# Will this change to a Trainium2 kernel pass its check?

The kernel runs 3 model parts in a row (gemma1b, dsv2, olmo1) on the 8 cores of one Trainium2 chip. It is written with Tile and Bass and kept as a source tree under src/, which a build step joins into one file. The check builds it, runs it in the instruction-level simulator with the race detector on, and compares the outputs with a reference. The source before the change passes.

## The change

~~~diff
--- a/src/common/kit.py
+++ b/src/common/kit.py
@@ -7,6 +7,7 @@
 from src.common.stream import Stream
 BF = mybir.dt.bfloat16
 F32 = mybir.dt.float32
+I32 = mybir.dt.int32
 ALU = mybir.AluOpType
 ACT = mybir.ActivationFunctionType
 X = mybir.AxisListType.X
--- a/src/common/stream.py
+++ b/src/common/stream.py
@@ -1,6 +1,8 @@
 from src.common.lanes import Mark
 def tiles(dram, k0, k1, p=128):
     return dram[p * k0 : p * k1, :].rearrange("(k p) c -> p k c", p=p)
+def columns(total, each):
+    return [slice(c, min(c + each, total)) for c in range(0, total, each)]
 class Stream:
     def __init__(self, k, depth=16):
         self.k, self.depth, self.count = k, depth, 0
--- a/src/dsv2/inputs.py
+++ b/src/dsv2/inputs.py
@@ -1,8 +1,8 @@
 import concourse.bass as bass
 from src.common.consts import Batch
 from src.common.kit import BF
-from src.common.stream import tiles
-from src.dsv2.config import FF, HIDDEN, PAD
+from src.common.stream import columns, tiles
+from src.dsv2.config import D, FF, HIDDEN, PAD
 def load_small(k):
     batch = Batch(k, k.pool, "dsv2_small")
     for name in ("cos", "sin"):
@@ -15,17 +15,18 @@
 def load_tiles(k, name, k0, k1, after=()):
     out = {"w_q": "d_wq_raw", "w_lift": "d_lift", "w_o": "d_wo"}[name]
     k.m.setdefault(("loaded", out), []).append(k.stream.load(k.sb[out][:, k0:k1, :], tiles(k.ins[f"dsv2_{name}"], k0, k1), after))
-def load_up(k, name, k0, k1, after):
-    out = k.sb[f"d_{name}"][:, FF * k0 : FF * k1].rearrange("p (k c) -> p k c", c=FF)
-    k.m.setdefault(f"d_{name}", []).append(k.stream.load(out, tiles(k.ins[f"dsv2_w_{name}"], k0, k1), after))
+def load_up(k, name, c, after):
+    out, c = k.sb[f"d_{name}"][:, 0 : FF * 16].rearrange("p (k c) -> p k c", c=FF), columns(FF, FF // 2)[c]
+    for k0 in (0, 8):
+        src = tiles(k.ins[f"dsv2_w_{name}"], k0, k0 + 8)[:, :, c]
+        k.m.setdefault(f"d_{name}", []).append(k.stream.load(out[:, k0 : k0 + 8, c], src, after))
 def pad(k, after):
     k.pool.wait(after)
     for name in ("d_gate", "d_up"):
         k.m["d_pad"] = k.pool.done(k.nc.gpsimd.memset(k.sb[name][:, 16 * FF : 16 * FF + PAD], 0.0))
-def load_down(k, k0, k1, after):
-    down, n, full = k.ins["dsv2_w_down"], HIDDEN[-1][1], min(k1, 5)
-    if k0 < full:
-        k.m.setdefault("d_down", []).append(k.stream.load(k.sb["d_down"][:, k0:full, :], tiles(down, k0, full), after))
-    if k1 == 6:
-        k.m.setdefault("d_down", []).append(k.stream.load(k.sb["d_down"][0:n, 5, :], down[640:684, :], after))
+def load_down(k, after):
+    down, n = k.ins["dsv2_w_down"], HIDDEN[-1][1]
+    for c in columns(D, 256):
+        k.m.setdefault("d_down", []).append(k.stream.load(k.sb["d_down"][:, 0:5, c], tiles(down, 0, 5)[:, :, c], after))
+    k.m["d_down"].append(k.stream.load(k.sb["d_down"][0:n, 5, :], down[640:684, :], after))
 
--- a/src/dsv2/lift.py
+++ b/src/dsv2/lift.py
@@ -2,7 +2,7 @@
 from src.common.norms import column_sums
 from src.common.ops import activate, mm, rsqrt, tt
 def _latents(k, g, j):
-    return k.sb[f"kvT{g}"][:, 0, 128 * j : 128 * j + 128]
+    return k.sb[f"kvT{g}"][:, 128 * j : 128 * j + 128]
 def latent_squares(k, g):
     k.m["lat_sq", g] = []
     for j in range(4):
--- a/src/dsv2/mlp.py
+++ b/src/dsv2/mlp.py
@@ -5,7 +5,7 @@
     (_, n), (h, c0), h0 = GROUPS[g], half(g), HIDDEN[j][0]
     k.pe.wait(k.m["d_pad"], k.m[w], k.m["xg", h], k.banks.free[bank])
     for kt in range(16):
-        t = mm(k, k.banks.acc(bank, 128, n), k.sb[w][:, FF * kt + h0 : FF * kt + h0 + 128], k.sb[f"xg{h}"][:, kt // 2, kt % 2, c0 : c0 + n],
+        t = mm(k, k.banks.acc(bank, 128, n), k.sb[w][:, FF * kt + h0 : FF * kt + h0 + 128], k.sb[f"xg{h}"][:, kt // 2, 128 * (kt % 2) + c0 : 128 * (kt % 2) + c0 + n],
                kt == 0, kt == 15, mark=kt == 15)
     return t
 def up_tile(k, g, j, banks):
@@ -36,16 +36,17 @@
     lane.wait(t)
     out = src[:, 4 * quad : 4 * quad + 4, i, :]
     e = k.banks.free[bank] = act_copy(k, out, y) if on_act else copy(k.dve, out, y)
-    if quad == 0:
-        k.m["d_y first", g] = e
-    else:
-        k.m["d_y", g, i] = k.exchange.scatter(sb[f"d_y_dst{g}"][:, :, i, :], src[:, :, i, :], "R p S t -> S p R t", after=[k.m["d_y first", g], e])
-def finish(k, g, i, bank):
+    k.m["d_y part", g, i, quad] = e
+    if i and quad:
+        parts = [k.m["d_y part", g, a, b] for a in (0, 1) for b in (0, 1)]
+        k.m["d_y", g] = k.exchange.scatter(sb[f"d_y_dst{g}"][:], src[:], "R p S i t -> S p R i t", after=parts)
+def finish(k, g, bank):
     sb, (c0, n) = k.sb, GROUPS[g]
-    y = k.banks.acc(bank, 128, n)
-    k.pe.wait(k.m["d_y", g, i], k.banks.free[bank])
+    y = k.banks.acc(bank, 128, 2 * n)
+    k.pe.wait(k.m["d_y", g], k.banks.free[bank])
     for r in range(8):
-        t = mm(k, y, k.c["ident"], sb[f"d_y_dst{g}"][:, r, i, :], r == 0, r == 7, mark=r == 7)
+        t = mm(k, y, k.c["ident"], sb[f"d_y_dst{g}"][:, r, :, :], r == 0, r == 7, mark=r == 7)
     k.dve.wait(t)
-    k.m["y1b", g, i] = k.banks.free[bank] = tt(k.dve, sb["y1b"][:, i, c0 : c0 + n], y, sb["x2"][:, i, c0 : c0 + n], ALU.add)
+    cols, y = slice(c0, c0 + n), y.rearrange("p (i t) -> p i t", i=2)
+    k.m["y1b", g] = k.banks.free[bank] = tt(k.dve, sb["y1b"][:, :, cols], y, sb["x2"][:, :, cols], ALU.add)
 
--- a/src/dsv2/out.py
+++ b/src/dsv2/out.py
@@ -1,5 +1,5 @@
 import concourse.bass as bass
-from src.common.kit import ALU, F32, X
+from src.common.kit import ALU, F32, I32, X
 from src.common.norms import over_tokens, squares
 from src.common.ops import copy, mm, rsqrt, tt
 from src.dsv2.config import YT
@@ -17,28 +17,28 @@
     shape = lambda a: a.rearrange("p (r o t) -> p r o t", r=8, o=1)
     dve.wait(k.m["d_out", g], k.m["gains"])
     for m in (0, 1):
-        x = sb[f"yT{g}"][:, :, bass.ds((k.dve_pid * 2 + m) % YT, 1), :]
+        x = sb[f"yr{g}"][:, :, bass.ds((k.dve_pid * 2 + m) % YT, 1), :]
         a = tt(dve, shape(sb["x2"][:, m, _cols(g)]), shape(k.banks.acc(bank, 128, 128, 128 * m)), x, ALU.add)
     k.banks.free[bank] = k.m["x2", g] = a
     dve.wait(a)
-    e = tt(dve, sb["xg_src"][:, g, :, :], sb["x2"][:, :, _cols(g)], over_tokens(k.g["d_m"], 128), ALU.mult)
-    before = [k.m["y0b", 2], k.m["y0_rows", 2].read if g else None]
-    k.m["xg", g] = k.exchange.gather(sb[f"xg{g}"][:], sb["xg_src"][:, g, :, :], "R p m t -> S p R m t", after=[e, *before])
+    e = tt(dve, sb["xg_src"][:, g, 0:256].rearrange("p (m t) -> p m t", m=2), sb["x2"][:, :, _cols(g)], over_tokens(k.g["d_m"], 128), ALU.mult)
+    k.m["xg_src", g] = e
     k.m["x2_sq", g] = squares(k, sb["x2"][:, :, _cols(g)], a, sb["x2_sq"][:, :, _cols(g)])
-def send_sums(k, g, bank):
-    sb, src = k.sb, k.sb.tiny(f"part_src{g}", [128, 1], F32)
-    sb.tiny(f"part{g}", [128, 8, 1], F32)
+def send(k, g, bank):
+    sb = k.sb
     k.pe.wait(k.m["x2_sq", g], k.m["ones"], k.banks.free[bank])
     for m in (0, 1):
         t = mm(k, k.banks.acc(bank, 128, 1), sb["x2_sq"][:, m, _cols(g)], sb["ones"][:, 0:1], m == 0, m == 1, mark=m == 1)
     k.dve.wait(t)
-    a = k.banks.free[bank] = copy(k.dve, src[:], k.banks.acc(bank, 128, 1))
-    k.m["part", g] = k.exchange.gather(sb[f"part{g}"][:], src[:], "R p c -> S p R c", after=[a])
+    a = k.banks.free[bank] = copy(k.dve, sb["xg_src"].bitcast(F32)[:, g, 128:129], k.banks.acc(bank, 128, 1))
+    before = [k.m["y0b", 2], k.m["y0_rows", 2].read if g else None]
+    k.m["xg", g] = k.exchange.gather(sb[f"xg{g}"].bitcast(I32)[:], sb["xg_src"].bitcast(I32)[:, g, :], "R p c -> S p R c", after=[a, k.m["xg_src", g], *before])
 def token_scales(k, g, bank):
     sb = k.sb
     total, scale = sb.tiny(f"x2_total{g}", [128, 1], F32), sb.tiny(f"x2_scale{g}", [128, 1], F32)
-    k.dve.wait(k.m["part", g])
-    a = k.dve.done(k.nc.vector.tensor_reduce(out=total[:], in_=sb[f"part{g}"][:].rearrange("p r c -> p c r"), axis=X, op=ALU.add))
+    k.dve.wait(k.m["xg", g])
+    parts = sb[f"xg{g}"].bitcast(F32)[:, :, 128:129].rearrange("p r c -> p c r")
+    a = k.dve.done(k.nc.vector.tensor_reduce(out=total[:], in_=parts, axis=X, op=ALU.add))
     k.act.wait(a, k.m["eps"])
     a = rsqrt(k, scale[:], scale[:], total[:], 1.0 / 2048, sb["eps"][:])
     k.pe.wait(a, k.m["ident_f"], k.banks.free[bank])
--- a/src/dsv2/plan.py
+++ b/src/dsv2/plan.py
@@ -6,8 +6,9 @@
         ("d_down", [128, 6, 2048], BF))
     row("C", 27264, ("d_wq_raw", [128, 16, 384], BF), ("d_wkv_raw", [128, 16, 192], BF))
     row("A", 0, ("d_gate", [128, 16 * FF + PAD], BF), ("d_up", [128, 16 * FF + PAD], BF))
-    at = row("D", 43712, *((f"yT{h}", [128, 8, 9, 16], BF) for h in (0, 1)), *((f"r{h}", [128, 8, 16], F32) for h in (0, 1)),
-             *((f"kvT{h}", [128, 2, 512], BF) for h in (0, 1)), *((f"kv_src{h}", [128, 2, 64], BF) for h in (0, 1)))
+    at = row("D", 43712, *((f"yr{h}", [128, 8, 11, 16], BF) for h in (0, 1)),
+             *((f"kvT{h}", [128, 512], BF) for h in (0, 1)), *((f"kv_src{h}", [128, 64], BF) for h in (0, 1)),
+             *((f"k_raw{h}", [128, 128], BF) for h in (0, 1)))
     row("D", at, ("qn", [128, 2, 256], BF), ("q_raw", [128, 256], BF), ("q_rot", [128, 256], BF), ("d_t1", [128, 128], F32),
         ("d_t2", [128, 128], F32), ("d_cosT", [128, 256], BF), ("d_sinT", [128, 256], BF), ("d_mix_src", [128, 2, 128], BF),
         ("k_rot", [128, 256], BF), ("kn", [128, 2, 256], BF), ("x2", [128, 2, 256], F32))
@@ -16,8 +17,8 @@
         ("d_probT0", [128, 2, 128], BF), ("d_v", [128, 2, 256], BF), ("d_mix0", [128, 8, 2, 128], BF))
     row("D", 8704, ("lat_sq1", [128, 4, 128], BF), ("lat_r1", [128, 128], F32), ("d_probn1", [128, 2, 256], BF), ("d_probT1", [128, 2, 256], BF))
     row("D", 13312, ("d_mix1", [128, 8, 2, 128], BF))
-    row("D", 17408, ("xg1", [128, 8, 2, 128], BF), ("d_prob1", [128, 2, 256], F32))
-    row("D", 27136, ("xg0", [128, 8, 2, 128], BF), ("xg_src", [128, 2, 2, 128], BF))
+    row("D", 17408, ("xg1", [128, 8, 258], BF), ("d_prob1", [128, 2, 256], F32))
+    row("D", 27136, ("xg0", [128, 8, 258], BF), ("xg_src", [128, 2, 258], BF))
     row("D", 12288, ("x2_sq", [128, 2, 256], BF))
     row("D", 0, ("r2", [128, 256], F32), ("d_a", [128, 6, 128], BF))
     row("D", 3584, ("y1_tok", [128, 2, 256], BF), *((f"d_hid{g}", [128, 6, n], BF) for g, (_, n) in enumerate(GROUPS)), ("y1b", [128, 2, 256], BF))
--- a/src/dsv2/project.py
+++ b/src/dsv2/project.py
@@ -1,33 +1,36 @@
 import concourse.bass as bass
-from src.common.kit import ALU
+from src.common.kit import ALU, F32
 from src.common.ops import mm, tt
 from src.dsv2.config import YT
+def y_of(k, g):
+    return k.sb[f"yr{g}"][:, :, 0:9, :]
+def r_of(k, g):
+    return k.sb[f"yr{g}"].bitcast(F32)[:].rearrange("p r a b -> p r (a b)")[:, :, 72:88]
 def latents(k, g, bank):
-    sb, out, y = k.sb, k.banks.acc(bank, 128, 128), k.sb[f"yT{g}"]
-    k.pe.wait(k.m["yT", g], k.m["d_wkv"], k.banks.free[bank])
-    for part in (0, 1):
-        for kt in range(YT):
-            w = sb["d_wkv"][:, kt, 64 * part : 64 * part + 128]
-            t = mm(k, out[:, 64 * part : 64 * part + 64], w, y[:, bass.ds(k.pe_parity * 4, 4), kt, :], kt == 0, kt == YT - 1, mark=kt == YT - 1)
-    parity = k.dve_pid % 2
-    k.dve.wait(t, k.m["r", g])
-    for part in (0, 1):
-        r, shape = sb[f"r{g}"][:, bass.ds(parity * 4, 4), :], lambda a: a.rearrange("p (a b) -> p a b", a=4)
-        e = tt(k.dve, shape(sb[f"kv_src{g}"][:, part, :]), shape(out[:, 64 * part : 64 * part + 64]), r, ALU.mult)
-    k.banks.free[bank] = e
-    out = sb[f"kvT{g}"][:].rearrange("p f (r t) -> p f r t", r=8)
-    k.m["kvT", g] = k.exchange.gather(out, sb[f"kv_src{g}"][:], "R p f t -> S p f R t", after=[e])
+    sb, out, y = k.sb, k.banks.acc(bank, 128, 192), y_of(k, g)
+    k.pe.wait(k.m["yr", g], k.m["d_wkv"], k.banks.free[bank])
+    for kt in range(YT):
+        mm(k, out[:, 0:64], sb["d_wkv"][:, kt, 0:128], y[:, bass.ds(k.pe_parity * 4, 4), kt, :], kt == 0, kt == YT - 1)
+    for kt in range(YT):
+        t = mm(k, out[:, 64:192], sb["d_wkv"][:, kt, 64:192], y[:, :, kt, :], kt == 0, kt == YT - 1, mark=kt == YT - 1)
+    k.dve.wait(t, k.m["yr", g])
+    quarter = lambda a: a.rearrange("p (a b) -> p a b", a=4)
+    e = tt(k.dve, quarter(sb[f"kv_src{g}"][:]), quarter(out[:, 0:64]), r_of(k, g)[:, bass.ds(k.dve_pid % 2 * 4, 4), :], ALU.mult)
+    k.m["kvT", g] = k.exchange.gather(sb[f"kvT{g}"][:].rearrange("p (r t) -> p r t", r=8), sb[f"kv_src{g}"][:], "R p t -> S p R t", after=[e])
+    every = lambda a: a.rearrange("p (a b) -> p a b", a=8)
+    k.m["k_raw", g] = k.banks.free[bank] = tt(k.dve, every(sb[f"k_raw{g}"][64:128, :]), every(out[64:128, 64:192]), r_of(k, g)[64:128], ALU.mult)
 def _cols(g):
     return slice(128 * g, 128 * g + 128)
 def query_tile(k, g, part, bank):
     sb = k.sb
-    k.pe.wait(k.m["yT", g], k.m["d_wq"], k.banks.free[bank])
+    k.pe.wait(k.m["yr", g], k.m["d_wq"], k.banks.free[bank])
     for kt in range(YT):
-        t = mm(k, k.banks.acc(bank, 128, 128), sb["d_wq"][:, kt, 128 * part : 128 * part + 128], sb[f"yT{g}"][:, :, kt, :],
+        t = mm(k, k.banks.acc(bank, 128, 128), sb["d_wq"][:, kt, 128 * part : 128 * part + 128], y_of(k, g)[:, :, kt, :],
                kt == 0, kt == YT - 1, mark=kt == YT - 1)
-    k.dve.wait(t, k.m["r", g])
+    k.dve.wait(t, k.m["yr", g])
     out = sb["q_raw"][:, _cols(g)] if part == 2 else sb["qn"][:, part, _cols(g)]
-    e = tt(k.dve, out, k.banks.acc(bank, 128, 128), sb[f"r{g}"][:].rearrange("p a b -> p (a b)"), ALU.mult)
+    by_core = lambda a: a.rearrange("p (a b) -> p a b", a=8)
+    e = tt(k.dve, by_core(out), by_core(k.banks.acc(bank, 128, 128)), r_of(k, g), ALU.mult)
     k.m["query", g, part] = k.banks.free[bank] = e
 def _rotate(k, out, raw, ready, bank, g, swap, twice=None):
     sb, dve, acc = k.sb, k.dve, k.banks.acc(bank, 128, 256)
@@ -46,6 +49,6 @@
     k.m["q_rot", g] = _rotate(k, k.sb["q_rot"][:, _cols(g)], k.sb["q_raw"][:, _cols(g)], k.m["query", g, 2], bank, g, k.c["swap64"])
 def rotate_keys(k, g, bank):
     rows = slice(64, 128)
-    raw = k.sb[f"kvT{g}"][rows, 1, 0:128]
-    k.m["k_rot", g] = _rotate(k, k.sb["k_rot"][:, _cols(g)], raw, k.m["kvT", g], bank, g, k.c["swap_twice"][rows, :], k.c["twice"][rows, :])
+    raw = k.sb[f"k_raw{g}"][rows, :]
+    k.m["k_rot", g] = _rotate(k, k.sb["k_rot"][:, _cols(g)], raw, k.m["k_raw", g], bank, g, k.c["swap_twice"][rows, :], k.c["twice"][rows, :])
 
--- a/src/dsv2/rows.py
+++ b/src/dsv2/rows.py
@@ -1,7 +1,7 @@
 from src.common.ops import copy, turn
 def rows(k, tile, bank):
     sb, cols = k.sb, slice(128 * tile, 128 * tile + 128)
-    k.pe.wait([k.m["y1b", g, m] for g in ((0, 1), (2,))[tile] for m in (0, 1)], k.banks.free[bank])
+    k.pe.wait([k.m["y1b", g] for g in ((0, 1), (2,))[tile]], k.banks.free[bank])
     for m in (0, 1):
         t = turn(k, k.banks.turn(bank, 128, 128, 128 * m), sb["y1b"][:, m, cols], k.c["ident"], mark=True)
     k.dve.wait(t)
--- a/src/gemma1b/finish.py
+++ b/src/gemma1b/finish.py
@@ -1,4 +1,4 @@
-from src.common.kit import ALU, F32
+from src.common.kit import ALU, F32, I32
 from src.common.norms import squares, token_scale
 from src.common.ops import act_copy, tt, turn
 from src.gemma1b.config import EACH, KT
@@ -7,27 +7,30 @@
 def start(k, g, bank):
     y, ready = total(k, g, bank)
     k.banks.free[bank] = norm_start(k, g, y, ready, k.g["g_m2"])
+def y0_of(k, g):
+    return k.sb[f"yr_src{g}"][:, 0:9, :]
 def end(k, g, bank):
-    sb, y = k.sb, k.sb[f"y0b{g}"][:]
+    sb, y = k.sb, y0_of(k, g)
     a = norm_end(k, g, bank)
     k.dve.wait(a)
     k.m["y0b", g] = k.m["norm free", g % 2] = tt(k.dve, y, sb[f"yg{g % 2}"][:], sb["x1"][:, :, own(g)], ALU.add)
     if g < 2:
-        k.m["yT", g] = k.exchange.gather(sb[f"yT{g}"][:], y, "R p k t -> S p R k t", after=[k.m["y0b", g]])
         k.m["y0 sq", g] = squares(k, y, k.m["y0b", g], sb[f"nsq{g % 2}"][:])
-def send_scale(k, g, bank):
-    sb, name = k.sb, f"r_src{g}"
+def send(k, g, bank):
+    sb, src = k.sb, k.sb[f"yr_src{g}"]
     ones = [sb["twos"][:] if kt < 7 else sb["ones"][:] for kt in range(KT)]
     ready = [k.m["y0 sq", g], k.m["twos"]]
-    a = k.m["norm free", g % 2] = token_scale(k, sb[f"nsq{g % 2}"][:], ready, sb.tiny(name, [128, EACH], F32)[:], 2048, bank, ones)
-    k.m["r", g] = k.exchange.gather(sb[f"r{g}"][:], sb[name][:], "R p t -> S p R t", after=[a])
+    scale = src.bitcast(F32)[:].rearrange("p a b -> p (a b)")[:, 72:88]
+    a = k.m["norm free", g % 2] = token_scale(k, sb[f"nsq{g % 2}"][:], ready, scale, 2048, bank, ones)
+    k.m["yr", g] = k.exchange.gather(sb[f"yr{g}"].bitcast(I32)[:].rearrange("p r a b -> p r (a b)"), src.bitcast(I32)[:].rearrange("p a b -> p (a b)"),
+                                      "R p f -> S p R f", after=[a, k.m["y0b", g]])
 def rows(k, g, banks):
     sb, done, before = k.sb, [], k.m.get("y0 read")
     k.pe.wait(k.m["y0b", g])
     for b, k0, k1 in ((banks[0], 0, 5), (banks[1], 5, 9)):
         k.pe.wait(k.banks.free[b])
         for kt in range(k0, k1):
-            t = turn(k, k.banks.turn(b, EACH, 128, 128 * (kt - k0)), sb[f"y0b{g}"][:, kt, :], k.c["ident"], mark=kt == k1 - 1)
+            t = turn(k, k.banks.turn(b, EACH, 128, 128 * (kt - k0)), y0_of(k, g)[:, kt, :], k.c["ident"], mark=kt == k1 - 1)
         k.act.wait(t, before)
         e = k.banks.free[b] = act_copy(k, sb["y0_tok"][:, 128 * k0 : 128 * k1], k.banks.turn(b, EACH, 128 * (k1 - k0)))
         done.append(e)
--- a/src/gemma1b/inputs.py
+++ b/src/gemma1b/inputs.py
@@ -1,7 +1,7 @@
 import numpy as np
 import concourse.bass as bass
 from src.common.consts import NEVER, Batch, inline
-from src.common.stream import tiles
+from src.common.stream import columns, tiles
 from src.gemma1b.config import FF, GROUPS, HIDDEN, KT, PAD, WINDOW
 def masks():
     out = []
@@ -24,10 +24,10 @@
     out = k.sb[name][:, FF * k0 : FF * k1].rearrange("p (k c) -> p k c", c=FF)
     k.m.setdefault(name, []).append(k.stream.load(out, tiles(k.ins[f"gemma1b_{name}"], k0, k1), after))
 def load_down(k, k0, k1, after=()):
-    down, n = k.ins["gemma1b_w_down"], HIDDEN[-1][1]
-    full = min(k1, 6)
-    if k0 < full:
-        k.m.setdefault("w_down", []).append(k.stream.load(k.sb["w_down"][:, k0:full, :], tiles(down, k0, full), after))
+    down, n, full = k.ins["gemma1b_w_down"], HIDDEN[-1][1], min(k1, 6)
+    for c in columns(1152, 288):
+        if k0 < full:
+            k.m.setdefault("w_down", []).append(k.stream.load(k.sb["w_down"][:, k0:full, c], tiles(down, k0, full)[:, :, c], after))
     if k1 == 7:
         k.m.setdefault("w_down", []).append(k.stream.load(k.sb["w_down"][0:n, 6, :], down[768:864, :], after))
 def pad(k):
--- a/src/gemma1b/plan.py
+++ b/src/gemma1b/plan.py
@@ -18,7 +18,7 @@
     for slot in (0, 1):
         at = row("D", at, (f"nsq{slot}", [128, KT, EACH], BF), (f"yg{slot}", [128, KT, EACH], F32), (f"x1g{slot}", [128, KT, EACH], F32))
     for g in range(GROUPS):
-        at = row("D", at, (f"h_src{g}", [128, KT, EACH], BF), (f"y0b{g}", [128, KT, EACH], BF))
+        at = row("D", at, (f"h_src{g}", [128, KT, EACH], BF), (f"yr_src{g}", [128, KT + 2, EACH], BF))
     at = row("D", at, ("y0_tok", [16, 1152], BF))
     assert at <= 43712
     for g in range(GROUPS):
--- a/src/olmo1/project.py
+++ b/src/olmo1/project.py
@@ -10,7 +10,7 @@
     k.m["o_rot"] = stt(dve, sb.tiny("o_rot", [128, 128], BF)[:], k.c["swap128"], k.g["sin"], temp[:], ALU.mult, ALU.add)
     k.m["ones_f"] = k.pool.done(k.nc.gpsimd.memset(sb.tiny("ones_f", [128, 1], F32)[:], 1.0))
 def send(k):
-    k.m["y1T"] = k.exchange.gather(k.sb["y1T"][:], k.sb["y1b"][:, :, 0:48], "R p m t -> S p R m t", after=[k.m["y1b", 0, 0], k.m["y1b", 0, 1]])
+    k.m["y1T"] = k.exchange.gather(k.sb["y1T"][:], k.sb["y1b"][:, :, 0:48], "R p m t -> S p R m t", after=[k.m["y1b", 0]])
 def center(k, bank):
     sb, y = k.sb, k.sb["y1T"][:].rearrange("p r m t -> p (r m) t")
     mean, t = column_sums(k, bank, [y[:, j, :] for j in range(16)], sb["over2048"][:], [k.m["y1T"], k.m["over2048"]])
--- a/src/schedule.py
+++ b/src/schedule.py
@@ -68,29 +68,29 @@
     attend.scores(k, 1, 3)
     qkv.values(k, 2)
     turn_x.own_x(k, 6)
+    inputs.load_down(k, 0, 2, k.pe.last)
     attend.turn_probs(k, 0, 4)
     attend.turn_probs(k, 1, 5)
     attend.mix(k, 7)
 def gemma1b_out(k):
     consts.turn_gains(k, 6)
     fold.turn_tables(k, 7)
-    inputs.load_down(k, 0, 3, k.m["mix"])
+    d_inputs.load_kv(k, [k.m["mix"], k.m["kr", "q", 1], k.m["xo"]])
+    for k0 in (0, 8):
+        d_inputs.load_tiles(k, "w_q", k0, k0 + 8)
     out.w_o(k, 0)
     for g in range(3):
         out.residual(k, g, (1, 6, 7)[g], 0)
     act_tables.use(k, "gelu")
 def stream_for_dsv2(k):
     done = [k.m["x1", 2], k.m["y_attn"]]
-    inputs.load_down(k, 3, 7, k.m["hT", 0])
-    d_inputs.load_kv(k, [k.m["kr", "q", 1], k.m["xo"]])
-    for k0 in (0, 8):
-        d_inputs.load_tiles(k, "w_q", k0, k0 + 8)
+    inputs.load_down(k, 2, 7, k.m["hT", 0])
     d_inputs.load_tiles(k, "w_lift", 0, 4)
     d_inputs.load_tiles(k, "w_o", 0, 16)
     d_inputs.pad(k, done)
-    for name in ("gate", "up"):
-        for k0 in (0, 4, 8, 12):
-            d_inputs.load_up(k, name, k0, k0 + 4, done)
+    for half in (0, 1):
+        for name in ("gate", "up"):
+            d_inputs.load_up(k, name, half, done)
 UP = ((0, 2), (1, 3))
 def gemma1b_down(k, g, banks=(0, 1, 2)):
     for c in range(3):
@@ -99,28 +99,25 @@
     up = lambda g, j: mlp.up_tile(k, g, j, UP[j % 2])
     for j in range(7):
         up(0, j)
+        for i in {1: (0, 1), 2: (2, 3), 3: (4, 5), 4: (6, 7), 5: (8,)}.get(j, ()):
+            fold.fold_tile(k, "wkv", i)
+    fold.fold_tile(k, "wq", 0)
     gemma1b_down(k, 0, (4, 5, 6))
-    for i in range(5):
-        fold.fold_tile(k, "wkv", i)
-    up(1, 0), up(1, 1)
-    for i in range(5, 9):
-        fold.fold_tile(k, "wkv", i)
-    up(1, 2)
-    act_tables.use(k, "exp")
+    for j in range(3):
+        up(1, j)
+        fold.fold_tile(k, "wq", 2 * j + 1), fold.fold_tile(k, "wq", 2 * j + 2)
+    act_tables.use(k, "exp")
+    up(1, 3)
     finish.start(k, 0, 7)
-    up(1, 3)
+    up(1, 4)
     finish.end(k, 0, 4)
-    up(1, 4)
-    finish.send_scale(k, 0, 5)
+    up(1, 5)
+    finish.send(k, 0, 5)
     act_tables.use(k, "gelu")
-    fold.fold_tile(k, "wq", 0), fold.fold_tile(k, "wq", 1)
-    up(1, 5)
-    fold.fold_tile(k, "wq", 2), fold.fold_tile(k, "wq", 3)
     up(1, 6)
+    fold.fold_tile(k, "wq", 7), fold.fold_tile(k, "wq", 8)
     act_tables.use(k, "exp")
     gemma1b_down(k, 1)
-    for i in range(4, 9):
-        fold.fold_tile(k, "wq", i)
     fold.fold_lift(k)
 def queries(k, g, banks):
     for part, bank in zip((2, 0, 1), banks):
@@ -130,6 +127,7 @@
     late = lambda j: mlp.late_tile(k, 2, j, UP[j % 2])
     project.latents(k, 0, 4)
     queries(k, 0, (5, 6, 7))
+    project.rotate_keys(k, 0, 4)
     late(0)
     finish.start(k, 1, 4)
     lift.latent_squares(k, 0)
@@ -138,8 +136,7 @@
     lift.keys(k, 0, 0, 6)
     lift.keys(k, 0, 1, 7)
     lift.latent_scales(k, 0, 4)
-    finish.send_scale(k, 1, 5)
-    project.rotate_keys(k, 0, 4)
+    finish.send(k, 1, 5)
     lift.values(k, 0, 5)
     lift.scale_keys(k, 0, 0, 6)
     lift.scale_keys(k, 0, 1, 7)
@@ -154,6 +151,7 @@
     late(5)
     project.latents(k, 1, 4)
     queries(k, 1, (5, 6, 7))
+    project.rotate_keys(k, 1, 4)
     late(6)
     act_tables.use(k, "gelu")
     mlp.late_act(k, 2)
@@ -163,7 +161,6 @@
     lift.keys(k, 1, 0, 6)
     lift.keys(k, 1, 1, 7)
     lift.latent_scales(k, 1, 4)
-    project.rotate_keys(k, 1, 3)
     lift.values(k, 1, 5)
     lift.scale_keys(k, 1, 0, 6)
     lift.scale_keys(k, 1, 1, 7)
@@ -176,15 +173,14 @@
     finish.end(k, 2, 3)
     d_out.residual(k, 0, 4)
     d_attend.turn_probs(k, 1, 0, 5)
+    d_out.send(k, 0, 0)
     d_attend.turn_probs(k, 1, 1, 4)
-    d_out.send_sums(k, 0, 0)
     d_attend.mix(k, 1, 0, 6)
     d_attend.mix(k, 1, 1, 7)
     finish.rows(k, 2, (2, 3))
     o_project.prepare(k)
 def stream_for_olmo1(k):
-    for k0 in (0, 2, 4):
-        d_inputs.load_down(k, k0, k0 + 2, k.m["folded"])
+    d_inputs.load_down(k, k.m["folded"])
     k.m["kT free"] = k.m["up done", 2]
     for c in (0, 1):
         o_inputs.load_keys(k, c, [k.m["query", 1, 1], k.m["down", 2]])
@@ -206,7 +202,7 @@
     d_out.w_o(k, 1, 4)
     d_out.residual(k, 1, 4)
     up(0, 3), up(0, 4)
-    d_out.send_sums(k, 1, 5)
+    d_out.send(k, 1, 5)
     up(0, 5)
     act_tables.use(k, "silu")
     d_mlp.act(k, 0)
@@ -216,8 +212,7 @@
     up(1, 1)
     turn_keys(k, (4, 5), 2, 3)
     up(1, 2)
-    for i in (0, 1):
-        d_mlp.finish(k, 0, i, 6 + i)
+    d_mlp.finish(k, 0, 6)
     o_project.send(k)
     up(1, 3)
     turn_keys(k, (4, 5), 4, 5)
@@ -246,8 +241,7 @@
     o_attend.turn_scores(k, 4, 5, 6)
     up(2, 3)
     o_attend.softmax(k, 5, 6)
-    for i in (0, 1):
-        d_mlp.finish(k, 1, i, 7)
+    d_mlp.finish(k, 1, 7)
     rows.rows(k, 0, 7)
     up(2, 4)
     o_attend.turn_probs(k, 5, 6)
@@ -261,8 +255,7 @@
     down(2, 1, 2, 3)
     for name, arrival in (("y0_rows0", k.m["y0_rows", 0]), ("y0_rows1", k.m["y0_rows", 1]), ("y0_rows2", k.m["y0_rows", 2]), ("y1_all0", k.m["y1_rows", 0])):
         k.finished.output(k.sp, name, arrival)
-    for i in (0, 1):
-        d_mlp.finish(k, 2, i, 6 + i)
+    d_mlp.finish(k, 2, 6)
     rows.rows(k, 1, 5)
 def run(k):
     gemma1b_attention(k)
~~~

## Review

The diff moves tiles in src/dsv2/plan.py: row D at 43712 now holds yr0 and yr1, kvT, kv_src and k_raw, and xg0, xg1 and xg_src grow to 258 columns. Where does each row of that file start and end, and which tiles share bytes with the grown ones?

~~~text
$ cat -n src/dsv2/plan.py | sed -n '1,40p'
1	from src.common.kit import BF, F32
2	from src.dsv2.config import FF, GROUPS, PAD
3	def place(k):
4	    row = k.sb.row
5	    row("C", 0, ("d_wq", [128, 9, 384], BF), ("d_wkv", [128, 9, 192], BF), ("d_lift", [128, 4, 512], BF), ("d_wo", [128, 16, 256], BF),
6	        ("d_down", [128, 6, 2048], BF))
7	    row("C", 27264, ("d_wq_raw", [128, 16, 384], BF), ("d_wkv_raw", [128, 16, 192], BF))
8	    row("A", 0, ("d_gate", [128, 16 * FF + PAD], BF), ("d_up", [128, 16 * FF + PAD], BF))
9	    at = row("D", 43712, *((f"yT{h}", [128, 8, 9, 16], BF) for h in (0, 1)), *((f"r{h}", [128, 8, 16], F32) for h in (0, 1)),
10	             *((f"kvT{h}", [128, 2, 512], BF) for h in (0, 1)), *((f"kv_src{h}", [128, 2, 64], BF) for h in (0, 1)))
11	    row("D", at, ("qn", [128, 2, 256], BF), ("q_raw", [128, 256], BF), ("q_rot", [128, 256], BF), ("d_t1", [128, 128], F32),
12	        ("d_t2", [128, 128], F32), ("d_cosT", [128, 256], BF), ("d_sinT", [128, 256], BF), ("d_mix_src", [128, 2, 128], BF),
13	        ("k_rot", [128, 256], BF), ("kn", [128, 2, 256], BF), ("x2", [128, 2, 256], F32))
14	    row("D", 60096, ("fold", [128, 384], F32))
15	    row("D", 0, ("lat_sq0", [128, 4, 128], BF), ("lat_r0", [128, 128], F32), ("d_prob0", [128, 2, 128], F32), ("d_probn0", [128, 2, 128], BF),
16	        ("d_probT0", [128, 2, 128], BF), ("d_v", [128, 2, 256], BF), ("d_mix0", [128, 8, 2, 128], BF))
17	    row("D", 8704, ("lat_sq1", [128, 4, 128], BF), ("lat_r1", [128, 128], F32), ("d_probn1", [128, 2, 256], BF), ("d_probT1", [128, 2, 256], BF))
18	    row("D", 13312, ("d_mix1", [128, 8, 2, 128], BF))
19	    row("D", 17408, ("xg1", [128, 8, 2, 128], BF), ("d_prob1", [128, 2, 256], F32))
20	    row("D", 27136, ("xg0", [128, 8, 2, 128], BF), ("xg_src", [128, 2, 2, 128], BF))
21	    row("D", 12288, ("x2_sq", [128, 2, 256], BF))
22	    row("D", 0, ("r2", [128, 256], F32), ("d_a", [128, 6, 128], BF))
23	    row("D", 3584, ("y1_tok", [128, 2, 256], BF), *((f"d_hid{g}", [128, 6, n], BF) for g, (_, n) in enumerate(GROUPS)), ("y1b", [128, 2, 256], BF))
24	    row("D", 8704, *((f"d_y_src{g}", [128, 8, 2, n], BF) for g, (_, n) in enumerate(GROUPS)))
25	    row("D", 32768, *((f"d_y_dst{g}", [128, 8, 2, n], BF) for g, (_, n) in enumerate(GROUPS)))
26	    row("B", 24576, ("y1_all0", [128, 8, 256], BF), ("y1_all1", [128, 8, 256], BF))
~~~

The row in the diff gives 8448 bytes (2x2816 + 2x1024 + 2x128 + 2x256) where the old line gave 10240 (4608 + 1024 + 4096 + 512). The second D row therefore starts at 52160, not 53952, and d_prob1 ends at 23584 (17408 + 4128 + 2048). Which other files place tiles, or define row, so that their bytes can meet these?

~~~text
$ grep -rnE 'row\(|def tiny|sb\.tiny\(|assert' src
src/olmo1/project.py:6:    temp = sb.tiny("o_rot_t", [128, 128], F32)
src/olmo1/project.py:10:    k.m["o_rot"] = stt(dve, sb.tiny("o_rot", [128, 128], BF)[:], k.c["swap128"], k.g["sin"], temp[:], ALU.mult, ALU.add)
src/olmo1/project.py:11:    k.m["ones_f"] = k.pool.done(k.nc.gpsimd.memset(sb.tiny("ones_f", [128, 1], F32)[:], 1.0))
src/olmo1/project.py:30:    scale = sb.tiny("o_scale", [128, 48], F32)
src/olmo1/plan.py:4:    row("B", 0, ("o_kT", [128, 96, 128], BF), ("o_w", [128, 16, 768], BF))
src/olmo1/plan.py:5:    row("B", 24576 + 8192, ("y2_all", [48, 8, 256], BF))
src/olmo1/plan.py:6:    row("C", 0, ("o_keys", [128, 2, 16, 128], BF))
src/olmo1/plan.py:7:    at = row("C", 0, ("o_v0", [128, 64, 128], BF), ("y1T", [128, 8, 2, 48], BF), ("o_c", [128, 16, 48], BF), ("o_sq", [128, 16, 48], BF),
src/olmo1/plan.py:9:    assert at <= 22656
src/olmo1/plan.py:10:    row("D", 43712, ("o_v1", [128, 32, 128], BF), ("o_wo", [128, 16, 256], BF))
src/olmo1/plan.py:11:    at = row("D", 40960, ("o_e", [96, 128], F32), ("o_p", [96, 128], BF), ("o_pT", [128, 96], BF), ("o_qk", [128, 4, 48], BF),
src/olmo1/plan.py:13:    assert at <= 43712
src/olmo1/plan.py:14:    row("D", 25600, ("o_cg", [128, 16, 48], BF))
src/olmo1/plan.py:15:    row("D", 31232, ("o_s", [128, 96], F32))
src/olmo1/attend.py:19:    top, e_new, total, w = (sb.tiny(f"o_{n}", [PAIRS, 1], F32) for n in ("top", "e_new", "total", "w_new"))
src/olmo1/out.py:9:    y2 = sb.tiny("y2b", [128, 2, 48], BF)
src/olmo1/out.py:13:    tok = k.sb.tiny("y2_tok", [48, 256], BF)
src/main.py:30:    nc.sync.dma_start(out=outs[1][0:128, :], in_=row("y1_all0"))
src/main.py:31:    nc.sync.dma_start(out=outs[2][:, :], in_=row("y2_all"))
src/main.py:32:    nc.sync.dma_start(out=outs[1][128:256, :], in_=row("y1_all1"))
src/gemma1b/turn_x.py:21:        sb.tiny("x_ssq", [128, 3], F32)
src/gemma1b/turn_x.py:33:    w, r, ew = (sb.tiny(n, [128, 3], F32) for n in ("x_w", "x_r", "x_ew"))
src/gemma1b/plan.py:6:    row("A", 0, ("x_tok", [128, 3, 1152], BF), ("xT", [128, 9, 384], BF), ("w_k", [128, 9, 256], BF), ("w_v", [128, 9, 256], BF),
src/gemma1b/plan.py:8:    row("B", 0, ("w_gate", [128, KT * FF + PAD], BF), ("w_up", [128, KT * FF + PAD], BF), ("w_down", [128, 7, 1152], BF))
src/gemma1b/plan.py:9:    row("C", 22656, ("junk", [128, 3, 1152], BF), ("x48", [48, 1152], BF))
src/gemma1b/plan.py:10:    at = row("D", 0, ("mask", [128, 2, 384], BF), ("cos", [128, 3, 128], BF), ("sin", [128, 3, 128], BF), ("head_gains", [1, 512], BF),
src/gemma1b/plan.py:15:    at = row("D", at, ("mix_src", [128, 8, 2, 24], BF), ("mix", [128, 8, 2, 24], BF), ("cos_q", [128, 2, 128], BF), ("sin_q", [128, 2, 128], BF))
src/gemma1b/plan.py:16:    assert at <= 32768
src/gemma1b/plan.py:17:    at = row("D", 32768, ("xo", [128, KT, OWN], BF), ("x1", [128, KT, OWN], F32))
src/gemma1b/plan.py:19:        at = row("D", at, (f"nsq{slot}", [128, KT, EACH], BF), (f"yg{slot}", [128, KT, EACH], F32), (f"x1g{slot}", [128, KT, EACH], F32))
src/gemma1b/plan.py:21:        at = row("D", at, (f"h_src{g}", [128, KT, EACH], BF), (f"y0b{g}", [128, KT, EACH], BF))
src/gemma1b/plan.py:22:    at = row("D", at, ("y0_tok", [16, 1152], BF))
src/gemma1b/plan.py:23:    assert at <= 43712
src/gemma1b/plan.py:25:        row("D", BLOCK * g, (f"hT{g}", [128, 8, KT, EACH], BF), (f"hid{g}", [128, 7, 128], BF), (f"y_src{g}", [128, 8, KT, EACH], BF),
src/gemma1b/plan.py:27:    row("D", BLOCK * 2 + 2304 + 1792, ("gate2", [128, 7, 128], BF))
src/gemma1b/plan.py:28:    row("D", BLOCK * GROUPS, ("act1", [128, 2, 128], BF))
src/gemma1b/finish.py:22:    a = k.m["norm free", g % 2] = token_scale(k, sb[f"nsq{g % 2}"][:], ready, sb.tiny(name, [128, EACH], F32)[:], 2048, bank, ones)
src/gemma1b/qkv.py:32:        sb.tiny("h_ssq", [128, 5], F32), sb.tiny("h_rr", [128, 5], F32)
src/gemma1b/out.py:15:    sb.tiny("n_scale", [128, OWN], F32)
src/common/arena.py:15:        assert at % 32 == 0 and at + size <= room, (name, zone, at, size, room)
(76 lines in all)
~~~

src/olmo1/plan.py:10 puts o_v1 and o_wo at D 43712, so o_wo ends at 43712 + 8192 + 8192 = 60096. x2 began at 60096 (53952 + 6144) and now begins at 58304 (52160 + 6144), inside o_wo. The hazards are o_wo and o_v1 against the moved D tiles, d_prob1, yr_src, the new exchanges and DMA queues. Where are o_wo, o_v1 and x2 written and read?

~~~text
$ grep -rnE 'o_wo|o_v1|"x2"|o_v\{|load_wo|load_values|load_w_o|wo free|v free' src
src/olmo1/inputs.py:9:def load_values(k, part, after):
src/olmo1/inputs.py:11:    out = k.sb["o_v0"][:, CHUNK * part : CHUNK * part + CHUNK, :] if part < 4 else k.sb["o_v1"][:, CHUNK * (part - 4) : CHUNK * (part - 3), :]
src/olmo1/inputs.py:13:def load_wo(k, after):
src/olmo1/inputs.py:14:    k.m["o_wo"] = k.stream.load(k.sb["o_wo"][:], tiles(k.ins["olmo1_w_o"], 0, 16), after)
src/olmo1/plan.py:10:    row("D", 43712, ("o_v1", [128, 32, 128], BF), ("o_wo", [128, 16, 256], BF))
src/olmo1/attend.py:52:        v = sb["o_v0"][:, pair, :] if pair < 64 else sb["o_v1"][:, pair - 64, :]
src/olmo1/out.py:5:    k.pe.wait(k.m["o_mix"], k.m["o_wo"], k.banks.free[bank])
src/olmo1/out.py:8:            t = mm(k, out[:, m, :], sb["o_wo"][:, j, 128 * m : 128 * m + 128], sb["o_mix"][:, j // 2, j % 2, :], j == 0, j == 15, mark=j == 15)
src/schedule.py:242:        o_inputs.load_values(k, part, [k.m["d_out", 1], k.m["xg", 1], k.m["keys read", 5] if part == 0 else None])
src/schedule.py:243:    o_inputs.load_wo(k, ())
src/dsv2/mlp.py:50:    k.m["y1b", g, i] = k.banks.free[bank] = tt(k.dve, sb["y1b"][:, i, c0 : c0 + n], y, sb["x2"][:, i, c0 : c0 + n], ALU.add)
src/dsv2/plan.py:13:        ("k_rot", [128, 256], BF), ("kn", [128, 2, 256], BF), ("x2", [128, 2, 256], F32))
src/dsv2/out.py:21:        a = tt(dve, shape(sb["x2"][:, m, _cols(g)]), shape(k.banks.acc(bank, 128, 128, 128 * m)), x, ALU.add)
src/dsv2/out.py:22:    k.banks.free[bank] = k.m["x2", g] = a
src/dsv2/out.py:24:    e = tt(dve, sb["xg_src"][:, g, :, :], sb["x2"][:, :, _cols(g)], over_tokens(k.g["d_m"], 128), ALU.mult)
src/dsv2/out.py:27:    k.m["x2_sq", g] = squares(k, sb["x2"][:, :, _cols(g)], a, sb["x2_sq"][:, :, _cols(g)])
~~~

The grep showed src/schedule.py:243 calling o_inputs.load_wo with an empty after, and src/dsv2/mlp.py:50 reading x2 in finish, so the overlap 58304 to 60096 matters. In the order of the schedule, which finish calls stand after line 243, and what stands before it on the load queue?

~~~text
$ cat -n src/schedule.py | sed -n '184,263p'
184	    o_project.prepare(k)
185	def stream_for_olmo1(k):
186	    for k0 in (0, 2, 4):
187	        d_inputs.load_down(k, k0, k0 + 2, k.m["folded"])
188	    k.m["kT free"] = k.m["up done", 2]
189	    for c in (0, 1):
190	        o_inputs.load_keys(k, c, [k.m["query", 1, 1], k.m["down", 2]])
191	    for i in range(3):
192	        for k0 in (0, 8):
193	            o_inputs.load_projection(k, i, k0, k0 + 8, ())
194	def turn_keys(k, banks, *halves):
195	    for n in halves:
196	        o_keys.turn_half(k, n // 2, n % 2, banks[n % 2], n % 2 == 1)
197	        if n % 2 and n // 2 < 4:
198	            o_inputs.load_keys(k, n // 2 + 2, k.m["keys read", n // 2])
199	def dsv2_mlp_and_olmo1(k):
200	    up = lambda g, j: d_mlp.up_tile(k, g, j, UP[j % 2])
201	    def down(g, *quads, banks=(0, 1, 2, 3)):
202	        for n in quads:
203	            d_mlp.down(k, g, n // 2, n % 2, banks[n], n % 2 == 1)
204	    d_out.token_scales(k, 0, 5)
205	    up(0, 0), up(0, 1), up(0, 2)
206	    d_out.w_o(k, 1, 4)
207	    d_out.residual(k, 1, 4)
208	    up(0, 3), up(0, 4)
209	    d_out.send_sums(k, 1, 5)
210	    up(0, 5)
211	    act_tables.use(k, "silu")
212	    d_mlp.act(k, 0)
213	    up(1, 0)
214	    down(0, 0, 1, 2, 3, banks=(4, 5, 6, 7))
215	    turn_keys(k, (4, 5), 0, 1)
216	    up(1, 1)
217	    turn_keys(k, (4, 5), 2, 3)
218	    up(1, 2)
219	    for i in (0, 1):
220	        d_mlp.finish(k, 0, i, 6 + i)
221	    o_project.send(k)
222	    up(1, 3)
223	    turn_keys(k, (4, 5), 4, 5)
224	    up(1, 4)
225	    up(1, 5)
226	    d_mlp.act(k, 1)
227	    act_tables.use(k, "exp")
228	    o_project.center(k, 4)
229	    d_out.token_scales(k, 1, 5)
230	    up(2, 0)
231	    down(1, 0, 1)
232	    for i in range(3):
233	        o_project.project(k, i, 5)
234	    o_project.token_scales(k, 4)
235	    down(1, 2, 3)
236	    turn_keys(k, (6, 7), 6, 7)
237	    o_project.rotate(k, 4, 5)
238	    turn_keys(k, (6, 7), 8, 9)
239	    up(2, 1)
240	    turn_keys(k, (6, 7), 10, 11)
241	    for part in (2, 3, 4, 5, 0, 1):
242	        o_inputs.load_values(k, part, [k.m["d_out", 1], k.m["xg", 1], k.m["keys read", 5] if part == 0 else None])
243	    o_inputs.load_wo(k, ())
244	    o_attend.scores(k, 0, 96, 4)
245	    up(2, 2)
246	    o_attend.turn_scores(k, 4, 5, 6)
247	    up(2, 3)
248	    o_attend.softmax(k, 5, 6)
249	    for i in (0, 1):
250	        d_mlp.finish(k, 1, i, 7)
251	    rows.rows(k, 0, 7)
252	    up(2, 4)
253	    o_attend.turn_probs(k, 5, 6)
254	    o_attend.mix(k, 0, 96, 4)
255	    up(2, 5)
256	    act_tables.use(k, "silu")
257	    d_mlp.act(k, 2)
258	    o_out.w_o(k, 4)
259	    down(2, 0)
260	    o_out.rows(k, 5)
261	    down(2, 1, 2, 3)
262	    for name, arrival in (("y0_rows0", k.m["y0_rows", 0]), ("y0_rows1", k.m["y0_rows", 1]), ("y0_rows2", k.m["y0_rows", 2]), ("y1_all0", k.m["y1_rows", 0])):
263	        k.finished.output(k.sp, name, arrival)
~~~

The schedule at line 243 passes an empty after to load_wo, whose body at src/olmo1/inputs.py:13-14 calls k.stream.load. What does load in src/common/stream.py make a load wait for, on which queue does it go, and how are its marks counted now that the change adds loads?

~~~text
$ cat -n src/common/stream.py | sed -n '1,40p'
1	from src.common.lanes import Mark
2	def tiles(dram, k0, k1, p=128):
3	    return dram[p * k0 : p * k1, :].rearrange("(k p) c -> p k c", p=p)
4	class Stream:
5	    def __init__(self, k, depth=16):
6	        self.k, self.depth, self.count = k, depth, 0
7	        self.ring = [k.tc.alloc_semaphore(f"stream{i}") for i in range(depth)]
8	    def load(self, out, in_, after=()):
9	        sp = self.k.sp
10	        sp.wait(after)
11	        turn, slot = divmod(self.count, self.depth)
12	        self.count += 1
13	        if turn:
14	            sp.wait(Mark(self.ring[slot], 16 * turn))
15	        sp.eng.dma_start(out=out, in_=in_).then_inc(self.ring[slot], 16)
16	        return Mark(self.ring[slot], 16 * (turn + 1))
~~~

In src/schedule.py, finish for groups 1 and 2 stands after line 243. src/common/stream.py:8-15 showed that load waits only for after and for its ring slot, issued through k.sp, so load_wo adds no wait for x2 readers. Does row in src/common/arena.py, found by the placement grep, give fixed bytes without a guard between tiles?

~~~text
$ cat -n src/common/arena.py | sed -n '1,50p'
1	from concourse import mybir
2	BASE = 16512
3	ZONES = {"CONST": (0, 8192), "A": (8192, 46080), "B": (54272, 49152), "C": (103424, 47232), "D": (150656, 62176)}
4	SIZE = {mybir.dt.bfloat16: 2, mybir.dt.float32: 4}
5	class Arena:
6	    def __init__(self, nc):
7	        self.nc, self.tensors, self.tiny_at = nc, {}, ZONES["CONST"][0]
8	        self.used = set()
9	        nc.alloc_sbuf_tensor("arena", [128, sum(size for _, size in ZONES.values()) // 2], mybir.dt.bfloat16)
10	    def put(self, name, shape, dtype, zone, at):
11	        size = SIZE[dtype]
12	        for n in shape[1:]:
13	            size *= n
14	        start, room = ZONES[zone]
15	        assert at % 32 == 0 and at + size <= room, (name, zone, at, size, room)
16	        self.tensors[name] = self.nc.alloc_sbuf_tensor_at(name, list(shape), dtype, offset=BASE + start + at)
17	        return self.tensors[name]
18	    def tiny(self, name, shape, dtype):
19	        size = SIZE[dtype]
20	        for n in shape[1:]:
21	            size *= n
22	        at, self.tiny_at = self.tiny_at, self.tiny_at + (size + 31) // 32 * 32
23	        self.used.add(name)
24	        return self.put(name, shape, dtype, "CONST", at)
25	    def row(self, zone, at, *items):
26	        for name, shape, dtype in items:
27	            size = SIZE[dtype]
28	            for n in shape[1:]:
29	                size *= n
30	            self.put(name, shape, dtype, zone, at)
31	            at += (size + 31) // 32 * 32
32	        return at
33	    def __getitem__(self, name):
34	        self.used.add(name)
35	        return self.tensors[name]
~~~

src/common/arena.py:16 and 25-32 place each tile at a fixed offset with no guard between tiles, so x2 and o_wo truly share 58304 to 60096. Open is which fault is reported when a read of x2 and the o_wo DMA meet: how does the simulator under lib tell a race from a read of bytes that belong to another tensor?

~~~text
$ grep -rnE '[Rr]ace|uninitialized|stale|another tensor|overwritten' lib/concourse
(library or docs, not printed)
~~~

The list from lib/ did not show how the two faults are told apart. The diff merges exchanges and reorders loads, so where are scatter, gather, their counts, pe.last and keys read set?

~~~text
$ grep -rnE 'def (scatter|gather|wait|done|last|free|load_kv|fold_tile|fold_lift|turn_half)|keys read|alloc_semaphore|\.last\b' src
src/olmo1/keys.py:3:def turn_half(k, chunk, part, bank, on_act):
src/olmo1/keys.py:8:    k.m["keys read", chunk] = t
src/schedule.py:58:    inputs.load_up(k, "w_up", 0, 3, k.pe.last)
src/schedule.py:66:    inputs.load_up(k, "w_up", 6, 9, k.pe.last)
src/schedule.py:198:            o_inputs.load_keys(k, n // 2 + 2, k.m["keys read", n // 2])
src/schedule.py:242:        o_inputs.load_values(k, part, [k.m["d_out", 1], k.m["xg", 1], k.m["keys read", 5] if part == 0 else None])
src/common/finished.py:3:        self.k, self.sem = k, k.tc.alloc_semaphore("finished")
src/common/finished.py:7:        sem = self.landed[name] = self.k.tc.alloc_semaphore(f"landed_{name}")
src/common/finished.py:13:    def done(self):
src/common/stream.py:7:        self.ring = [k.tc.alloc_semaphore(f"stream{i}") for i in range(depth)]
src/common/lanes.py:7:        self.sem = tc.alloc_semaphore(f"lane_{name}")
src/common/lanes.py:9:    def done(self, inst):
src/common/lanes.py:12:        self.last = Mark(self.sem, self.count)
src/common/lanes.py:13:        return self.last
src/common/lanes.py:14:    def wait(self, *marks):
src/common/consts.py:26:        self.lane, self.sem, self.count = lane, k.tc.alloc_semaphore(name), 0
src/common/exchange.py:12:        arrived, read = self.k.tc.alloc_semaphore(f"arrived{n}"), self.k.tc.alloc_semaphore(f"read{n}")
src/common/exchange.py:25:    def gather(self, out, in_, word, after=()):
src/common/exchange.py:27:    def scatter(self, out, in_, word, after=()):
src/dsv2/inputs.py:11:def load_kv(k, after=()):
src/dsv2/fold.py:9:def fold_tile(k, what, j):
src/dsv2/fold.py:23:def fold_lift(k):
~~~

The grep pointed to src/common/exchange.py:12-27 for gather and scatter, src/common/lanes.py:9-14 for marks, and src/olmo1/keys.py:8 for keys read. Since the change alters which exchanges exist and in what order, on which engine is an exchange issued, with which semaphores, and can a merged exchange share a count?

~~~text
$ cat -n src/common/exchange.py | sed -n '1,60p'
1	from concourse import mybir
2	from src.common.lanes import Mark
3	F32 = mybir.dt.float32
4	class Exchange:
5	    def __init__(self, k):
6	        self.k, self.sends = k, 0
7	        self.all_read = []
8	    def _send(self, after, out, in_, **word):
9	        pool = self.k.pool
10	        pool.wait(after)
11	        n, self.sends = self.sends, self.sends + 1
12	        arrived, read = self.k.tc.alloc_semaphore(f"arrived{n}"), self.k.tc.alloc_semaphore(f"read{n}")
13	        trigger = pool.eng.remote_dma_broadcast_einops(out, in_, remote_sem=arrived, local_sem=read, **word)
14	        mark = Mark(arrived, trigger.ins.remote_sem_inc())
15	        mark.read = Mark(read, pool.eng.remote_dma_broadcast_local_sem_inc)
16	        mark.ready = after
17	        self.all_read.append(mark.read)
18	        return mark
19	    def prime(self):
20	        sb = self.k.sb
21	        if "prime_src" not in sb.tensors:
22	            self.k.m["prime_src"] = self.k.pool.done(self.k.nc.gpsimd.memset(sb.tiny("prime_src", [128, 2], F32)[:], 0.0))
23	        landing = sb.tiny(f"prime{self.sends}", [128, 8, 2], F32)
24	        self.all_read.append(self.gather(landing[:], sb["prime_src"][:], "R p c -> S p R c", after=[self.k.m["prime_src"]]))
25	    def gather(self, out, in_, word, after=()):
26	        return self._send(after, out, in_, repeat=word)
27	    def scatter(self, out, in_, word, after=()):
28	        return self._send(after, out, in_, rearrange=word)
~~~

src/common/exchange.py:8-18 issues every exchange through k.pool with its own arrived and read semaphores, so merged sends share no count. The remaining question for x2 is what finish waits for before its read: do the lines around src/dsv2/mlp.py:50, and down before them, put any wait between that read and the o_wo load?

~~~text
$ cat -n src/dsv2/mlp.py | sed -n '1,51p'
1	from src.common.kit import ACT, ALU
2	from src.common.ops import act_copy, activate, copy, mm, tt
3	from src.dsv2.config import FF, GROUPS, HIDDEN, half
4	def _product(k, g, j, w, bank):
5	    (_, n), (h, c0), h0 = GROUPS[g], half(g), HIDDEN[j][0]
6	    k.pe.wait(k.m["d_pad"], k.m[w], k.m["xg", h], k.banks.free[bank])
7	    for kt in range(16):
8	        t = mm(k, k.banks.acc(bank, 128, n), k.sb[w][:, FF * kt + h0 : FF * kt + h0 + 128], k.sb[f"xg{h}"][:, kt // 2, kt % 2, c0 : c0 + n],
9	               kt == 0, kt == 15, mark=kt == 15)
10	    return t
11	def up_tile(k, g, j, banks):
12	    sb, (c0, n), size = k.sb, GROUPS[g], HIDDEN[j][1]
13	    for w, bank, out in (("d_gate", banks[0], sb["d_a"]), ("d_up", banks[1], sb[f"d_hid{g}"])):
14	        t = _product(k, g, j, w, bank)
15	        k.dve.wait(t, k.m["r2", half(g)[0]], k.m.get("d_a free"))
16	        k.m["d_ab", g] = k.banks.free[bank] = tt(k.dve, out[0:size, j, 0:n], k.banks.acc(bank, size, n), sb["r2"][0:size, c0 : c0 + n], ALU.mult)
17	def act(k, g):
18	    sb, n, size = k.sb, GROUPS[g][1], HIDDEN[-1][1]
19	    parts = ((slice(0, 128), slice(0, 5)), (slice(0, size), slice(5, 6)))
20	    k.act.wait(k.m["d_ab", g])
21	    for rows, tiles in parts:
22	        s = activate(k, sb["d_a"][rows, tiles, 0:n], sb["d_a"][rows, tiles, 0:n], ACT.Silu)
23	    k.dve.wait(s)
24	    for rows, tiles in parts:
25	        hid = sb[f"d_hid{g}"][rows, tiles, :]
26	        k.m["d_hid", g] = k.m["d_a free"] = tt(k.dve, hid, sb["d_a"][rows, tiles, 0:n], hid, ALU.mult)
27	def down(k, g, i, quad, bank, on_act):
28	    sb, n, src = k.sb, GROUPS[g][1], k.sb[f"d_y_src{g}"]
29	    y = k.banks.acc(bank, 128, 4 * n).rearrange("p (s t) -> p s t", s=4)
30	    k.pe.wait(k.m["d_down"], k.m["d_hid", g], k.banks.free[bank])
31	    for s in range(4):
32	        m = 2 * (4 * quad + s) + i
33	        for j, (_, size) in enumerate(HIDDEN):
34	            t = mm(k, y[:, s, :], sb["d_down"][0:size, j, 128 * m : 128 * m + 128], sb[f"d_hid{g}"][0:size, j, :], j == 0, j == 5, mark=j == 5)
35	    lane = k.act if on_act else k.dve
36	    lane.wait(t)
37	    out = src[:, 4 * quad : 4 * quad + 4, i, :]
38	    e = k.banks.free[bank] = act_copy(k, out, y) if on_act else copy(k.dve, out, y)
39	    if quad == 0:
40	        k.m["d_y first", g] = e
41	    else:
42	        k.m["d_y", g, i] = k.exchange.scatter(sb[f"d_y_dst{g}"][:, :, i, :], src[:, :, i, :], "R p S t -> S p R t", after=[k.m["d_y first", g], e])
43	def finish(k, g, i, bank):
44	    sb, (c0, n) = k.sb, GROUPS[g]
45	    y = k.banks.acc(bank, 128, n)
46	    k.pe.wait(k.m["d_y", g, i], k.banks.free[bank])
47	    for r in range(8):
48	        t = mm(k, y, k.c["ident"], sb[f"d_y_dst{g}"][:, r, i, :], r == 0, r == 7, mark=r == 7)
49	    k.dve.wait(t)
50	    k.m["y1b", g, i] = k.banks.free[bank] = tt(k.dve, sb["y1b"][:, i, c0 : c0 + n], y, sb["x2"][:, i, c0 : c0 + n], ALU.add)
~~~

src/dsv2/mlp.py:46-50 shows finish waiting on d_y, its bank and its own matmul, and nothing about o_wo. Among the other placements are gemma1b rows from the placement grep. Where do yr_src, y0_tok, hT2, y_src2 and gate2 lie against d_prob1 ending at 23584 and the D row at 43712, and who holds C 27264 for the earlier d_wq_raw load?

~~~text
$ cat -n src/gemma1b/plan.py | sed -n '1,30p'
1	from src.common.kit import BF, F32
2	from src.gemma1b.config import EACH, FF, GROUPS, KT, OWN, PAD
3	BLOCK = 8704
4	def place(k):
5	    row = k.sb.row
6	    row("A", 0, ("x_tok", [128, 3, 1152], BF), ("xT", [128, 9, 384], BF), ("w_k", [128, 9, 256], BF), ("w_v", [128, 9, 256], BF),
7	        ("w_q", [128, 9, 256], BF), ("w_o", [128, 8, 1152], BF))
8	    row("B", 0, ("w_gate", [128, KT * FF + PAD], BF), ("w_up", [128, KT * FF + PAD], BF), ("w_down", [128, 7, 1152], BF))
9	    row("C", 22656, ("junk", [128, 3, 1152], BF), ("x48", [48, 1152], BF))
10	    at = row("D", 0, ("mask", [128, 2, 384], BF), ("cos", [128, 3, 128], BF), ("sin", [128, 3, 128], BF), ("head_gains", [1, 512], BF),
11	             ("ck", [128, 3, 256], F32), ("sk", [128, 3, 256], F32), ("cq", [128, 2, 256], F32), ("sq", [128, 2, 256], F32),
12	             ("kT", [128, 2, 384], BF), ("qT", [128, 2, 192], BF), ("v", [128, 3, 256], BF), ("t1", [128, 2, 256], F32),
13	             ("t2", [128, 2, 256], F32), ("kr", [128, 2, 256], BF), ("prob", [128, 2, 384], F32), ("probn", [128, 2, 384], BF),
14	             ("probT", [128, 3, 192], BF))
15	    at = row("D", at, ("mix_src", [128, 8, 2, 24], BF), ("mix", [128, 8, 2, 24], BF), ("cos_q", [128, 2, 128], BF), ("sin_q", [128, 2, 128], BF))
16	    assert at <= 32768
17	    at = row("D", 32768, ("xo", [128, KT, OWN], BF), ("x1", [128, KT, OWN], F32))
18	    for slot in (0, 1):
19	        at = row("D", at, (f"nsq{slot}", [128, KT, EACH], BF), (f"yg{slot}", [128, KT, EACH], F32), (f"x1g{slot}", [128, KT, EACH], F32))
20	    for g in range(GROUPS):
21	        at = row("D", at, (f"h_src{g}", [128, KT, EACH], BF), (f"y0b{g}", [128, KT, EACH], BF))
22	    at = row("D", at, ("y0_tok", [16, 1152], BF))
23	    assert at <= 43712
24	    for g in range(GROUPS):
25	        row("D", BLOCK * g, (f"hT{g}", [128, 8, KT, EACH], BF), (f"hid{g}", [128, 7, 128], BF), (f"y_src{g}", [128, 8, KT, EACH], BF),
26	            (f"y_dst{g}", [128, 8, KT, EACH], BF))
27	    row("D", BLOCK * 2 + 2304 + 1792, ("gate2", [128, 7, 128], BF))
28	    row("D", BLOCK * GROUPS, ("act1", [128, 2, 128], BF))
~~~

src/gemma1b/plan.py:25-27 gives y_src2 as D 21504 to 23808, so d_prob1 still ends inside it; yr_src moves y0_tok by 192 bytes to 40160, ending at 42464, under 43712; junk holds C 22656 to 29568, so the writers of junk remain open. The fold calls also move earlier: which banks, engines and waits does src/dsv2/fold.py use?

~~~text
$ cat -n src/dsv2/fold.py | sed -n '1,40p'
1	from src.common.kit import ALU, BF, F32
2	from src.common.ops import copy, stt, ts, turn
3	def _pairs(out, src, temp):
4	    if out.shape[1] == 192:
5	        return [(out, src, temp)]
6	    by_head = lambda a: a.rearrange("p (h c) -> p h c", h=2)
7	    return [(by_head(out[:, 0:256]), by_head(src)[:, :, 0:128], by_head(temp)[:, :, 0:128]),
8	            (by_head(out[:, 256:384]), by_head(src)[:, :, 128:192], by_head(temp)[:, :, 128:192])]
9	def fold_tile(k, what, j):
10	    sb, dve, g = k.sb, k.dve, k.g["d_a"]
11	    dest, raw, n = sb[f"d_{what}"], sb[f"d_{what}_raw"], {"wkv": 192, "wq": 384}[what]
12	    temp = sb["fold"][:, 0:n]
13	    dve.wait(k.m.get(f"d_{what}_raw"), k.m.get(("loaded", f"d_{what}_raw")), k.m["gains"], k.m.get("folded"))
14	    if j < 7:
15	        a = ts(dve, temp, raw[:, j + 9, :], g[:, j + 9 : j + 10], ALU.mult)
16	        dve.wait(a)
17	    for out, src, t in _pairs(dest[:, j, :], raw[:, j, :], temp):
18	        if j < 7:
19	            a = stt(dve, out, src, g[:, j : j + 1], t, ALU.mult, ALU.add)
20	        else:
21	            a = ts(dve, out, src, g[:, j : j + 1], ALU.mult)
22	    k.m["folded"] = k.m[f"d_{what}"] = a
23	def fold_lift(k):
24	    k.dve.wait(k.m["loaded", "d_lift"], k.m["gains"])
25	    for j in range(4):
26	        k.m["d_lift"] = ts(k.dve, k.sb["d_lift"][:, j, :], k.sb["d_lift"][:, j, :], k.g["d_c"][:, j : j + 1], ALU.mult)
27	def turn_tables(k, bank):
28	    wide = k.sb["fold"][:].bitcast(BF)[:, 0:512].rearrange("p (a b c d) -> p a b c d", a=2, b=2, c=4)
29	    k.pool.wait(k.m["dsv2_small"])
30	    for at, name in enumerate(("cos", "sin")):
31	        for i in (0, 1):
32	            a = copy(k.pool, wide[:, at, i], k.sb[f"d_{name}"][:, i, :].unsqueeze(1).to_broadcast([128, 4, 32]))
33	    k.pe.wait(a, k.banks.free[bank])
34	    for at in (0, 1):
35	        for i in (0, 1):
36	            src = wide[:, at, i].rearrange("p a b -> p (a b)")
37	            t = turn(k, k.banks.turn(bank, 128, 128, 256 * at + 128 * i), src, k.c["ident"], mark=i == 1)
38	    k.act.wait(t)
39	    from_psum = lambda name, at: k.act.done(k.nc.scalar.copy(k.sb[name][:], k.banks.turn(bank, 128, 256, at)))
40	    from_psum("d_cosT", 0)
~~~

src/dsv2/fold.py:9-22 shows fold_tile on k.dve alone, without a bank, waiting for its raw loads, so moving it touches no PSUM. Writers of junk in C against the earlier d_wq_raw load were not read and stay open. The question is whether the overlap of o_wo and x2 is reported as a race between accesses that nothing orders.

## Verdict

1. src/dsv2/plan.py:9-13: the first D row shrinks from 10240 to 8448 bytes, so x2 moves from 60096 (43712+10240+6144) to 58304..60352 (43712+8448+6144).
2. src/olmo1/plan.py:10, unchanged: o_v1 is D 43712..51904 and o_wo 51904..60096. Before, x2 began exactly at the end of o_wo. Now 58304..60096 belongs to both; src/common/arena.py:16 places at fixed offsets without a guard between tiles.
3. src/schedule.py:243 issues load_wo with an empty after; src/common/stream.py:8-15 adds a ring wait alone. Ahead on SP, line 242 waits for d_out 1, xg 1 and keys read 5, none of which follows a finish of group 1 or 2.
4. finish for groups 1 and 2 (after line 243) reads x2 on DVE (src/dsv2/mlp.py:46-50) and waits for d_y, bank and matmul. PE takes the o_wo wait in o_out.w_o, after finish of group 1. Nothing orders the read of group 1 and the DMA write: this weighs most.
5. Closed: exchanges have fresh semaphores (src/common/exchange.py:12); y0_tok ends at 42464, below 43712 (src/gemma1b/plan.py:22-23); d_prob1 ends at 23584, inside y_src2 as before; fold_tile uses DVE without a bank (src/dsv2/fold.py:9-22).
6. Open: writers of junk against the earlier d_wq_raw load, and a likely second symptom, group 2 reading overwritten x2. The race likely comes first.

Forecast: data race.

## The check

~~~text
tile_stack_gemma1b_dsv2_olmo1.py: 42 modules, 1555 lines
E   concourse.bass_interp.WorkerRaceCondition: Worker process crashed during simulation: 8 (exit code 1)
E   Worker 8 raised bass_rust.RaceCondition: Single-core race (core 7)
E   READ(timed_kernel/x2_182) without proper synchronization with prior op WRITE(timed_kernel/o_wo_226) that updates stream4 to 80, but this READ only waited on stream4 >= 64. The prior op is SDMA packets on HWDGE queue of SP (qSPDynamicHW) engines 0,1,2,3,4,5,6,7,8,9,10,11,12,13,14,15 (#68 on engine 0).
E   Prior Instruction I-3617 :  SP DMACopy wait:S[stream4]>=64 out=[dt.bfloat16@timed_kernel/o_wo_226_set:[[4096, 128], [256, 16], [1, 256]]] in=[dt.bfloat16@olmo1_w_o_set:[[1024, 32], [32768, 16], [1, 1024]]] queue=qSPDynamicHW mode=Copy oob_is_err=True cce_op=AluOpType.bypass single_packet=False dst_dge_shape=(262144, 4, 512, 16, 1048576, 32, 0, 1) ant_dge_precooked=False  update:S[stream4]+=16 layer=timed_kernel
E   Current Instruction I-3822 : DVE TensorTensor wait:S[lane_pe]>=264 out=[dt.bfloat16@timed_kernel/y1b_207_set+48:[[512, 128], [256, 2], [1, 80]]] in=[dt.float32@bank7_set:[[512, 128], [1, 160]], dt.float32@timed_kernel/x2_182_set+48:[[512, 128], [256, 2], [1, 80]]] op=AluOpType.add  update:S[lane_dve]++1 layer=timed_kernel
E   Prior WRITE AP: PhysicalAccessPattern(ap=[[16384, 32], [256, 16], [4096, 4], [1, 256]], offset=0, dtype=dt.bfloat16, dynamic_ap_info=None, memref='timed_kernel/o_wo_226', memsetref='timed_kernel/o_wo_226_set', shape_register=None, bass_ap=None)
E   Current READ AP: PhysicalAccessPattern(ap=[[512, 128], [256, 2], [1, 80]], offset=48, dtype=dt.float32, dynamic_ap_info=None, memref='timed_kernel/x2_182', memsetref='timed_kernel/x2_182_set', shape_register=None, bass_ap=None)
E   Shadow view of prior WRITE:2334
E   Shadow view of current READ:2343
E   Prior Instruction Traceback:
E     File "test_sim_stack_gemma1b_dsv2_olmo1.py", line 1161, in test_tile_stack_gemma1b_dsv2_olmo1
E       _rtest()
E     File "test_sim_stack_gemma1b_dsv2_olmo1.py", line 867, in test_tile_stack_gemma1b_dsv2_olmo1
E       _ret = tile_stack_gemma1b_dsv2_olmo1_kernel(tc, ins, outs)
E     File "src/main.py:25, in tile_stack_gemma1b_dsv2_olmo1_kernel
E       schedule__run(k)
E     File "src/schedule.py:267, in schedule__run
E       schedule__dsv2_mlp_and_olmo1(k)
E     File "src/schedule.py:238, in schedule__dsv2_mlp_and_olmo1
E       olmo1_inputs__load_wo(k, ())
E     File "src/olmo1/inputs.py:14, in olmo1_inputs__load_wo
E       k.m["o_wo"] = k.stream.load(k.sb["o_wo"][:], common_stream__tiles(k.ins["olmo1_w_o"], 0, 16), after)
E     File "src/common/stream.py:17, in load
E       sp.eng.dma_start(out=out, in_=in_).then_inc(self.ring[slot], 16)
E   Current Instruction Traceback:
E     File "test_sim_stack_gemma1b_dsv2_olmo1.py", line 1161, in test_tile_stack_gemma1b_dsv2_olmo1
E       _rtest()
E     File "test_sim_stack_gemma1b_dsv2_olmo1.py", line 867, in test_tile_stack_gemma1b_dsv2_olmo1
E       _ret = tile_stack_gemma1b_dsv2_olmo1_kernel(tc, ins, outs)
E     File "src/main.py:25, in tile_stack_gemma1b_dsv2_olmo1_kernel
E       schedule__run(k)
E     File "src/schedule.py:267, in schedule__run
E       schedule__dsv2_mlp_and_olmo1(k)
E     File "src/schedule.py:244, in schedule__dsv2_mlp_and_olmo1
E       dsv2_mlp__finish(k, 1, 7)
E     File "src/dsv2/mlp.py:51, in dsv2_mlp__finish
E       k.m["y1b", g] = k.banks.free[bank] = common_ops__tt(k.dve, sb["y1b"][:, :, cols], y, sb["x2"][:, :, cols], common_kit__ALU.add)
E     File "src/common/ops.py:14, in common_ops__tt
E       return lane.done(lane.eng.tensor_tensor(out=out, in0=a, in1=b, op=op))
E   caused by RuntimeError: in instruction I-3822: OpDebugInfo(OpDebugInfoData { op_name: None, tensorizer_id: None, filename: Some("tile_stack_gemma1b_dsv2_olmo1.py"), lineno: Some(287), bass_funcname: Some("common_ops__tt"), kernel_name: Some("test_tile_stack_gemma1b_dsv2_olmo1:timed_kernel"), 
1 failed
~~~

## Finding the cause

The check answered with a race: DVE read x2 in finish of group 1 without a wait for the o_wo load on stream4, which the placement overlap predicts. The next point is the exact text of the changed src/dsv2/plan.py, and whether 53952 is still free for the second D row once the first one ends at 52160.

~~~text
$ cat -n src/dsv2/plan.py | sed -n '1,28p'
1	from src.common.kit import BF, F32
2	from src.dsv2.config import FF, GROUPS, PAD
3	def place(k):
4	    row = k.sb.row
5	    row("C", 0, ("d_wq", [128, 9, 384], BF), ("d_wkv", [128, 9, 192], BF), ("d_lift", [128, 4, 512], BF), ("d_wo", [128, 16, 256], BF),
6	        ("d_down", [128, 6, 2048], BF))
7	    row("C", 27264, ("d_wq_raw", [128, 16, 384], BF), ("d_wkv_raw", [128, 16, 192], BF))
8	    row("A", 0, ("d_gate", [128, 16 * FF + PAD], BF), ("d_up", [128, 16 * FF + PAD], BF))
9	    at = row("D", 43712, *((f"yr{h}", [128, 8, 11, 16], BF) for h in (0, 1)),
10	             *((f"kvT{h}", [128, 512], BF) for h in (0, 1)), *((f"kv_src{h}", [128, 64], BF) for h in (0, 1)),
11	             *((f"k_raw{h}", [128, 128], BF) for h in (0, 1)))
12	    row("D", at, ("qn", [128, 2, 256], BF), ("q_raw", [128, 256], BF), ("q_rot", [128, 256], BF), ("d_t1", [128, 128], F32),
13	        ("d_t2", [128, 128], F32), ("d_cosT", [128, 256], BF), ("d_sinT", [128, 256], BF), ("d_mix_src", [128, 2, 128], BF),
14	        ("k_rot", [128, 256], BF), ("kn", [128, 2, 256], BF), ("x2", [128, 2, 256], F32))
15	    row("D", 60096, ("fold", [128, 384], F32))
16	    row("D", 0, ("lat_sq0", [128, 4, 128], BF), ("lat_r0", [128, 128], F32), ("d_prob0", [128, 2, 128], F32), ("d_probn0", [128, 2, 128], BF),
17	        ("d_probT0", [128, 2, 128], BF), ("d_v", [128, 2, 256], BF), ("d_mix0", [128, 8, 2, 128], BF))
18	    row("D", 8704, ("lat_sq1", [128, 4, 128], BF), ("lat_r1", [128, 128], F32), ("d_probn1", [128, 2, 256], BF), ("d_probT1", [128, 2, 256], BF))
19	    row("D", 13312, ("d_mix1", [128, 8, 2, 128], BF))
20	    row("D", 17408, ("xg1", [128, 8, 258], BF), ("d_prob1", [128, 2, 256], F32))
21	    row("D", 27136, ("xg0", [128, 8, 258], BF), ("xg_src", [128, 2, 258], BF))
22	    row("D", 12288, ("x2_sq", [128, 2, 256], BF))
23	    row("D", 0, ("r2", [128, 256], F32), ("d_a", [128, 6, 128], BF))
24	    row("D", 3584, ("y1_tok", [128, 2, 256], BF), *((f"d_hid{g}", [128, 6, n], BF) for g, (_, n) in enumerate(GROUPS)), ("y1b", [128, 2, 256], BF))
25	    row("D", 8704, *((f"d_y_src{g}", [128, 8, 2, n], BF) for g, (_, n) in enumerate(GROUPS)))
26	    row("D", 32768, *((f"d_y_dst{g}", [128, 8, 2, n], BF) for g, (_, n) in enumerate(GROUPS)))
27	    row("B", 24576, ("y1_all0", [128, 8, 256], BF), ("y1_all1", [128, 8, 256], BF))
~~~

The file shows the second D row placed at the end of the first (lines 9 to 12), with 52160 to 53952 left empty if it returns to its old start. The question is whether the check passes once x2 again begins where o_wo ends.

The message names a DVE read of x2 in finish of group 1 that waited for stream4 >= 64, while the o_wo DMA raises stream4 to 80. The change shrank the first D row of src/dsv2/plan.py from 10240 to 8448 bytes, and line 12 places the next row at its end, so x2 moved from 60096 to 58304..60352. src/olmo1/plan.py:10 keeps o_wo at 51904..60096, which now covers x2 up to 60096. In the schedule load_wo takes an empty after and is issued before finish of group 1, and that finish waits for d_y, its bank and its matmul, so the DMA may overwrite x2 unordered with its read. Starting the second row at 53952 (43712 + 10240) puts x2 back at 60096, where o_wo ends.

~~~diff
--- a/src/dsv2/plan.py
+++ b/src/dsv2/plan.py
@@ -9,7 +9,8 @@
     at = row("D", 43712, *((f"yr{h}", [128, 8, 11, 16], BF) for h in (0, 1)),
              *((f"kvT{h}", [128, 512], BF) for h in (0, 1)), *((f"kv_src{h}", [128, 64], BF) for h in (0, 1)),
              *((f"k_raw{h}", [128, 128], BF) for h in (0, 1)))
-    row("D", at, ("qn", [128, 2, 256], BF), ("q_raw", [128, 256], BF), ("q_rot", [128, 256], BF), ("d_t1", [128, 128], F32),
+    assert at <= 53952
+    row("D", 53952, ("qn", [128, 2, 256], BF), ("q_raw", [128, 256], BF), ("q_rot", [128, 256], BF), ("d_t1", [128, 128], F32),
         ("d_t2", [128, 128], F32), ("d_cosT", [128, 256], BF), ("d_sinT", [128, 256], BF), ("d_mix_src", [128, 2, 128], BF),
         ("k_rot", [128, 256], BF), ("kn", [128, 2, 256], BF), ("x2", [128, 2, 256], F32))
     row("D", 60096, ("fold", [128, 384], F32))
~~~

The kernel likely passes: x2 ends at 62144, below the zone's 62176, and shares no byte with o_wo, while the merged exchanges and the new load order stay as the change made them. A second fault from the earlier d_wq_raw load, whose C neighbours were not all read, is possible but less likely.

~~~text
tile_stack_gemma1b_dsv2_olmo1.py: 42 modules, 1556 lines
Relative error of output 0 in the simulator: 4.993e-03
Relative error of output 1 in the simulator: 6.614e-03
Relative error of output 2 in the simulator: 7.559e-03
1 passed
~~~

## Why

In src/dsv2/plan.py the change shrank the first D row from 10240 to 8448 bytes. The next row starts at its end, so x2 moved from 60096 to 58304. src/olmo1/plan.py:10, left unchanged, keeps o_wo at 51904..60096, so x2 came to lie partly inside it. The RaceCondition on core 7 names the DVE read of x2 in finish of group 1, which had only waited for stream4 >= 64, while the o_wo DMA raises stream4 to 80. Starting the second row at 53952 returned x2 to 60096, and that run passed.

In these runs load_wo stood before finish of group 1, whose read of x2 did not wait for that load: this failed with x2 starting at 58304, inside o_wo, and held with x2 starting at 60096, where o_wo ends.

Read before the verdict: src/dsv2/plan.py:1-40, src/schedule.py:184-263, src/common/stream.py:1-40, src/common/arena.py:1-50, src/common/exchange.py:1-60, src/dsv2/mlp.py:1-51, src/gemma1b/plan.py:1-30, src/dsv2/fold.py:1-40.
